# Will this change to a Trainium2 kernel pass its check?

The kernel runs 3 model parts in a row (gptneo, yuan, nllbd) on the 8 cores of one Trainium2 chip. It is written with Tile and Bass and kept as a source tree under src/, which a build step joins into one file. The check builds it, runs it in the instruction-level simulator with the race detector on, and compares the outputs with a reference. The source before the change passes.

## The change

~~~diff
--- a/src/common/env.py
+++ b/src/common/env.py
@@ -1,6 +1,7 @@
 from contextlib import ExitStack
 from concourse import mybir
 from src.common.arena import Arena
+from src.common.pipe import Pipe
 from src.common.stream import Stream
 BF16 = mybir.dt.bfloat16
 F32 = mybir.dt.float32
@@ -16,6 +17,7 @@
     def __enter__(self):
         self.arena = Arena(self.tc, self.stack)
         self.stream = Stream(self.tc)
+        self.pipe = Pipe(self.tc)
         return self
     def __exit__(self, *exc):
         return self.stack.__exit__(*exc)
--- a/src/common/layout.py
+++ b/src/common/layout.py
@@ -32,17 +32,17 @@
     **{f"w_o_{i}": (128 * K + 4 * K * i, 4 * K, "keys2", "crossout") for i in range(2)},
     "mix_t": (125 * K + 512, 512, "values", "crossout"),
     "yo_part0": (32 * K, 2 * K, "part", "sum1"),
-    "yo_part1": (34 * K, 2 * K, "crossout", "final"),
+    "yo_part1": (34 * K, 2 * K, "crossfold", "final"),
     **{f"w_o3_{i}": (64 * K + 8 * K * i, 8 * K, "values", "selfmix") for i in range(2)},
     **{f"w_co3_{i}": (80 * K + 8 * K * i, 8 * K, "part", "crossmix") for i in range(2)},
     "w_up3": (96 * K, 8 * K, "part", "mlp"),
     "w_down3": (104 * K, 8 * K, "part", "mlp"),
     **{f"w_att3_{i}": (136 * K + 2 * K * i, 2 * K, "values", "cross") for i in range(4)},
-    **{f"w_att3_{i}": (160 * K + 2 * K * (i - 4), 2 * K, "values", "ln2") for i in (4, 5)},
-    "mem": (152 * K, 6 * K, "values", "memory"),
-    "mem_t": (118 * K, 6 * K, "memory", "ln2"),
-    "kc_t": (124 * K, 768, "cross", "crossmix"),
-    "vc": (124 * K + 768, 768, "cross", "crossmix"),
+    **{f"w_att3_{i}": (160 * K + 2 * K * (i - 4), 2 * K, "keys3", "ln1") for i in (4, 5)},
+    "mem": (152 * K, 6 * K, "keys3", "memory"),
+    "mem_t": (118 * K, 6 * K, "memory", "ln1"),
+    "kc_t": (124 * K, 768, "self", "cross"),
+    "vc": (124 * K + 768, 768, "self", "crossmix"),
     "rows3": (164 * K, 6 * K, "probs", "final"),
     "xn3": (0, 2 * K, "self", "mlp"),
     "h3": (2 * K, 2 * K, "self", "mlp"),
@@ -60,7 +60,7 @@
     "wf3_0": (170 * K, 2 * K, "part", "selfproj"),
     "wf3_1": (172 * K, 2 * K, "part", "selfproj"),
     "wf3_2": (174 * K, 2 * K, "part", "selfproj"),
-    "wf3_3": (158 * K, 2 * K, "cross", "cross"),
+    "wf3_3": (158 * K, 2 * K, "crossfold", "cross"),
     "wf3_up": (40 * K, 8 * K, "crossout", "mlp"),
     "x_blk": (203 * K, 512, "load", "sum0"),
     "y0_blk": (203 * K + 512, 512, "sum0", "qkv"),
@@ -124,8 +124,8 @@
     "mix": (3, 1, "values", "part"),
     "yo0": (4, 1, "part", "part"),
     "yo1": (5, 1, "part", "part"),
-    "yo2": (3, 1, "crossout", "crossout"),
-    "yo3": (4, 1, "crossout", "crossout"),
+    "yo2": (0, 1, "crossfold", "crossfold"),
+    "yo3": (1, 1, "crossfold", "crossfold"),
     "mem_t0": (0, 1, "memory", "memory"),
     "mem_t1": (1, 1, "memory", "memory"),
     "mem_t2": (4, 1, "memory", "memory"),
@@ -145,14 +145,14 @@
     "s3_1": (1, 1, "selfmix", "selfmix"),
     "p3_t": (2, 1, "selfmix", "selfmix"),
     "mix3": (3, 1, "selfmix", "selfmix"),
-    "fold_cq": (2, 1, "cross", "cross"),
+    "fold_cq": (3, 1, "crossfold", "crossfold"),
     "mem_t0": (0, 1, "memory", "memory"),
     "mem_t1": (1, 1, "memory", "memory"),
     "mem_t2": (2, 1, "memory", "memory"),
-    "kc": (0, 1, "ln2", "cross"),
-    "vc": (1, 1, "ln2", "cross"),
-    "c_t0": (2, 1, "ln2", "ln2"),
-    "c_t1": (3, 1, "ln2", "ln2"),
+    "kc": (6, 1, "ln1", "self"),
+    "vc": (7, 1, "ln1", "self"),
+    "c_t0": (2, 1, "cross", "cross"),
+    "c_t1": (3, 1, "cross", "cross"),
     "cq": (4, 1, "cross", "cross"),
     "cs_0": (2, 1, "crossmix", "crossmix"),
     "cs_1": (3, 1, "crossmix", "crossmix"),
@@ -172,8 +172,9 @@
     "warm_self": (5, 1, "self", "selfproj"),
     "warm_soft": (4, 1, "selfmix", "selfmix"),
     "warm_mix": (4, 1, "crossfold", "crossfold"),
+    "warm_ln2": (4, 1, "ln2", "ln2"),
     "warm_cmix": (1, 1, "crossout", "crossout"),
-    "warm_csoft": (1, 1, "crossmix", "crossmix"),
+    "warm_csoft": (1, 1, "cross", "crossmix"),
     "warm_ln3": (4, 1, "ln3", "ln3"),
     "warm_last": (2, 1, "final", "final"),
 }
--- a/src/common/pipe.py
+++ b/src/common/pipe.py
@@ -1,16 +1,17 @@
 ENGINES = ("dve", "act")
+SETS = 3
 class Step:
     def __init__(self, bank, fill, turn, empty, ready, out):
         self.bank, self.fill, self.turn, self.empty, self.ready, self.out = bank, fill, turn, empty, ready, out
 class Pipe:
-    def __init__(self, env, name, sets=2):
-        self.env, self.name, self.runs = env, name, 0
-        alloc = env.tc.alloc_semaphore
-        self.sets = [{e: alloc(f"{name}_{e}{i}") for e in ("pe", *ENGINES)} for i in range(sets)]
-    def run(self, steps, reads, empty_reads=()):
-        nc, sem = self.env.nc, self.sets[self.runs % len(self.sets)]
+    def __init__(self, tc):
+        self.tc, self.nc, self.runs = tc, tc.nc, 0
+        self.sets = [{e: tc.alloc_semaphore(f"pipe_{e}{i}") for e in ("pe", *ENGINES)} for i in range(SETS)]
+        self.thin_sem = tc.alloc_semaphore("thin")
+    def run(self, name, steps, reads, empty_reads=()):
+        nc, sem = self.nc, self.sets[self.runs % SETS]
         self.runs += 1
-        with self.env.tc.tile_critical(name=f"{self.name}{self.runs}", done=self._done(sem, steps, reads, empty_reads)):
+        with self.tc.tile_critical(name=f"{name}_{self.runs}", done=self._done(sem, steps, reads, empty_reads)):
             for step in steps:
                 step.fill().then_inc(sem["pe"], 1)
             seen = {0: -1, 1: -1}
@@ -19,6 +20,10 @@
                     (nc.scalar if step.turn else nc.vector).wait_ge(sem["pe"], step.ready + 1)
                     seen[step.turn] = step.ready
                 step.empty().then_inc(sem[ENGINES[step.turn]], 1)
+    def thin(self, name, body, tiles):
+        self.runs += 1
+        with self.tc.tile_critical(name=f"{name}_{self.runs}", done={(self.thin_sem, 1): [t[:] for t in tiles]}):
+            body().then_inc(self.thin_sem, 1)
     @staticmethod
     def _done(sem, steps, reads, empty_reads):
         done = {(sem["pe"], len(steps)): [t[:] for t in reads]}
--- a/src/common/stream.py
+++ b/src/common/stream.py
@@ -1,11 +1,14 @@
-RING = 8
+RING = 6
+SMALL = 3
 SHORT = 1024
 class Stream:
     def __init__(self, tc):
         self.tc, self.nc = tc, tc.nc
         self.sems = [tc.alloc_semaphore(f"stream{i}") for i in range(RING)]
-        self.count = 0
-        self.groups = 0
+        self.small_sems = {
+            swdge: [tc.alloc_semaphore(f"small{'_pool' * swdge}{i}") for i in range(SMALL)] for swdge in (False, True)
+        }
+        self.count, self.groups = 0, 0
     def load(self, tile, src, dst=None, longest=None):
         self.loads(tile, [(tile[:] if dst is None else dst, src)], longest)
     def loads(self, tile, pairs, longest=None):
@@ -17,7 +20,7 @@
     def hold(self, tile):
         self.nc.sync.keepalive_nop([self.nc.sync.lower_ap(tile[:])])
     def group(self, tile, pairs, engine):
-        sem = self.tc.alloc_semaphore(f"small{self.groups}")
+        sem = self.small_sems[engine is self.nc.gpsimd][self.groups % SMALL]
         self.groups += 1
         with self.tc.tile_critical(name=f"small{self.groups}", done={(sem, 16 * len(pairs)): [tile[:]]}):
             for dst, src in pairs:
--- a/src/common/thin.py
+++ /dev/null
@@ -1,9 +0,0 @@
-class Thin:
-    def __init__(self, env, name):
-        self.env, self.name, self.runs = env, name, 0
-        self.sem = env.tc.alloc_semaphore(name)
-    def run(self, body, tiles):
-        self.runs += 1
-        with self.env.tc.tile_critical(name=f"{self.name}{self.runs}", done={(self.sem, 1): [t[:] for t in tiles]}):
-            body().then_inc(self.sem, 1)
-
--- a/src/gptneo/down.py
+++ b/src/gptneo/down.py
@@ -1,6 +1,6 @@
 from functools import partial
 from src.common.env import P
-from src.common.pipe import Pipe, Step
+from src.common.pipe import Step
 from src.common.turn import copy
 from src.gptneo.config import D, MT
 def run(env, hid):
@@ -18,6 +18,6 @@
     def empty(n):
         return copy(env, n, part[:, n * 512 : (n + 1) * 512], banks[n][:])
     steps = [Step(banks[n], partial(fill, n), n % 2, partial(empty, n), n, part) for n in range(4)]
-    Pipe(env, "down", 1).run(steps, [*env.w_down, *hid])
+    env.pipe.run("down", steps, [*env.w_down, *hid])
     return part
 
--- a/src/gptneo/up.py
+++ b/src/gptneo/up.py
@@ -1,6 +1,6 @@
 from functools import partial
 from src.common.env import ACT, P
-from src.common.pipe import Pipe, Step
+from src.common.pipe import Step
 from src.gptneo.config import KT, MT
 def run(env, k, h):
     nc = env.nc
@@ -22,6 +22,6 @@
             out=hid[m][:], in_=banks[m // 4][:, m % 4, :], func=ACT.Gelu_apprx_tanh, bias=bias[:, m : m + 1]
         )
     steps = [Step(banks[m // 4], partial(fill, m), 1, partial(empty, m), m // 4 * 4 + 3, hid[m]) for m in range(MT)]
-    Pipe(env, "up", 1).run(steps, [*env.w_up, h], [k.vecs1.tile])
+    env.pipe.run("up", steps, [*env.w_up, h], [k.vecs1.tile])
     return hid
 
--- a/src/nllbd/cross.py
+++ b/src/nllbd/cross.py
@@ -1,5 +1,5 @@
 from src.common.warm import warm
-from src.nllbd import attend, memory
+from src.nllbd import attend
 from src.nllbd import fold as folding
 from src.nllbd.config import KT
 def fold(env, k):
@@ -9,10 +9,10 @@
     folding.biases(env, "fold_cq", [(env.w_att[3], 0)], row, k.vecs3["nllbd_b_cq"], k.bias_cq)()
 def run(env, k, xch, res, mem):
     h = attend.normed(env, k, [bank[:] for bank, _ in res], ("c_t0", "c_t1"))
-    fold(env, k)
+    warm(env, k, "warm_csoft", 2)
     q = attend.project_t(env, "cq", env.w_cq3, h)
     q_t = attend.queries(env, k, q, k.bias_cq)
-    memory.store(env, k, mem)
+    warm(env, k, "warm_csoft", 2)
     s = attend.scores(env, k, ("cs_0", "cs_1"), q_t, mem.k_t)
     warm(env, k, "warm_csoft", 4)
     p_t = attend.probabilities(env, k, s, "cp_t")
--- a/src/nllbd/memory.py
+++ b/src/nllbd/memory.py
@@ -1,6 +1,6 @@
 from functools import partial
 from src.common.env import BF16, P
-from src.common.pipe import Pipe, Step
+from src.common.pipe import Step
 from src.common.turn import copy, scale_shift
 from src.nllbd.config import KT, MEM, RT
 class Memory:
@@ -17,7 +17,7 @@
     def empty(r):
         return copy(env, r, out.turned[:, :, r * P : (r + 1) * P], banks[r][:])
     steps = [Step(banks[r], partial(fill, r), r % 2, partial(empty, r), r, out.turned) for r in range(RT)]
-    Pipe(env, "memory", 1).run(steps, [env.mem, k.ident])
+    env.pipe.run("memory", steps, [env.mem, k.ident])
     return out
 def keys_values(env, k, mem):
     nc = env.nc
--- a/src/nllbd/mlp.py
+++ b/src/nllbd/mlp.py
@@ -1,6 +1,6 @@
 from functools import partial
 from src.common.env import ACT, ALU, P
-from src.common.pipe import Pipe, Step
+from src.common.pipe import Step
 from src.common.turn import copy
 from src.nllbd import attend
 from src.nllbd import fold as folding
@@ -35,7 +35,7 @@
             return env.nc.scalar.activation(out=hid[m][:], in_=acc, func=ACT.Relu, bias=bias)
         return env.nc.vector.tensor_scalar(out=hid[m][:], in0=acc, scalar1=bias, scalar2=0.0, op0=ALU.add, op1=ALU.max)
     steps = [Step(banks[m // 2], partial(fill, m), m // 2, partial(empty, m), m // 2 * 2 + 1, hid[m]) for m in range(MT)]
-    Pipe(env, "mlp_up", 1).run(steps, [env.w_upf3, h], [k.stat])
+    env.pipe.run("mlp_up", steps, [env.w_upf3, h], [k.stat])
     return hid
 def _down(env, k, res_b, hid):
     nc = env.nc
@@ -53,6 +53,6 @@
     def empty(c):
         return copy(env, c, part[:, c * 512 : (c + 1) * 512], banks[c][:])
     steps = [Step(banks[c], partial(fill, c), c, partial(empty, c), c, part) for c in range(2)]
-    Pipe(env, "mlp_down", 1).run(steps, [res_b, *hid, env.w_down3, k.ones_8, k.ident_8, k.rows3])
+    env.pipe.run("mlp_down", steps, [res_b, *hid, env.w_down3, k.ones_8, k.ident_8, k.rows3])
     return part
 
--- a/src/nllbd/weights.py
+++ b/src/nllbd/weights.py
@@ -19,21 +19,24 @@
     k.vecs3 = Vectors(env, "vecs3", [("nllbd_" + n, width) for n, width in VECS], queue)
     k.rows3 = env.sbuf("rows3", [1, 3, D])
     env.stream.group(k.rows3, [(k.rows3[:, i, :], row(n)) for i, n in enumerate(("b_o", "b_co", "b_down"))], queue)
-def first(env):
+def memory(env):
     env.w_att = [env.sbuf(f"w_att3_{i}", [P, KT, P]) for i in range(len(ATT))]
-    _attention(env, "w_q", "w_k", "w_v")
     env.mem = env.sbuf("mem", [P, RT, D])
     env.stream.load(env.mem, env.ins["nllbd_mem"][:, :].rearrange("(r p) d -> p r d", p=P))
+    _attention(env, "w_ck", "w_cv")
+def first(env):
+    _attention(env, "w_q", "w_k", "w_v")
+    env.w_o3 = [_rows_half(env, "w_o", "w_o3", 0)]
 def second(env, arrived):
     env.stream.hold(arrived)
-    env.w_o3 = [_rows_half(env, "w_o", "w_o3", half) for half in range(2)]
+    env.w_o3.append(_rows_half(env, "w_o", "w_o3", 1))
+    _attention(env, "w_cq")
+    outproj.load(env, 1)
 def third(env, arrived):
     env.stream.hold(arrived)
-    _attention(env, "w_ck", "w_cv", "w_cq")
+    env.w_co3 = [_rows_half(env, "w_co", "w_co3", half) for half in range(2)]
     env.w_up3 = env.sbuf("w_up3", [P, KT, HID])
     env.stream.load(env.w_up3, _rows(env, "w_up"))
-    env.w_co3 = [_rows_half(env, "w_co", "w_co3", half) for half in range(2)]
-    outproj.load(env, 1)
 def fourth(env, arrived):
     env.stream.hold(arrived)
     env.w_down3 = env.sbuf("w_down3", [P, MT, D])
--- a/src/schedule.py
+++ b/src/schedule.py
@@ -39,6 +39,7 @@
         qkv.turn(env, k, q)
         cache.turn(6)
         qkv.operand(env, k, q)
+        nllbd_weights.memory(env)
         outproj.load(env, 0)
         for c in (6, 7):
             vals.load(c)
@@ -64,22 +65,26 @@
         mem = memory.turn(env, k)
         y1, stats = outproj.total(env, k, xch, sent0, 0)
         selfattn.fold_biases(env, k)
-        warm(env, k, "warm_ln1", 14)
+        memory.keys_values(env, k, mem)
+        warm(env, k, "warm_ln1", 6)
         nllbd_weights.second(env, xch.rx["yuan_y0"])
         h = selfattn.norm(env, k, y1, stats)
+        memory.store(env, k, mem)
         res, heads = selfattn.run(env, k, xch, y1, h)
         nllbd_weights.third(env, heads)
         env.stream.store(env.outs[1][:, 0:1024].rearrange("p (r f) -> p r f", f=128), y1)
-        warm(env, k, "warm_mix", 9)
+        warm(env, k, "warm_mix", 3)
+        part1 = outproj.partial_sums(env, mix, 1)
+        cross.fold(env, k)
+        warm(env, k, "warm_mix", 5)
         selfattn.finish(env, k, res, heads)
-        memory.keys_values(env, k, mem)
+        sent1 = outproj.send(xch, part1, 1)
+        warm(env, k, "warm_ln2", 9)
         heads = cross.run(env, k, xch, res, mem)
         nllbd_weights.fourth(env, heads)
-        part1 = outproj.partial_sums(env, mix, 1)
         mlp.fold(env, k)
-        warm(env, k, "warm_cmix", 3)
+        warm(env, k, "warm_cmix", 7)
         cross.finish(env, k, res, heads)
-        sent1 = outproj.send(xch, part1, 1)
         warm(env, k, "warm_ln3", 9)
         h = mlp.norm(env, k, res)
         y1b, _ = outproj.total(env, k, xch, sent1, 1)
--- a/src/yuan/keys.py
+++ b/src/yuan/keys.py
@@ -1,6 +1,6 @@
 from functools import partial
 from src.common.env import BF16, P
-from src.common.pipe import Pipe, Step
+from src.common.pipe import Step
 from src.common.stream import SHORT
 from src.common.turn import copy
 from src.yuan.config import CHUNK, CHUNKS, E, G, SUB, U
@@ -13,7 +13,6 @@
         self.env, self.k = env, k
         self.src = groups_of(env.ins["yuan_k_past"])
         self.raw, self.k_t = {}, []
-        self.pipe = Pipe(env, "keys")
     def load(self, c):
         raw = self.raw[c] = self.env.sbuf(f"k_raw{c}", [P, CHUNK, U, E])
         flat, src = raw[:].rearrange("p i u e -> p i (u e)"), self.src[:, c * CHUNK : (c + 1) * CHUNK, :]
@@ -29,7 +28,7 @@
             n = c * CHUNK + i
             bank = self.env.psum(f"k_t{n % 4}", [P, G, U, SUB], BF16)
             steps.append(Step(bank, partial(self._fill, bank, c, i), ENGINES[n % 8], partial(self._empty, bank, k_t, n), i, k_t))
-        self.pipe.run(steps, [self.raw[c], self.k.ident])
+        self.env.pipe.run("keys", steps, [self.raw[c], self.k.ident])
     def _fill(self, bank, c, i):
         for u in range(U):
             last = self.env.nc.tensor.transpose(bank[:, :, u, :], self.raw[c][:, i, u, :], self.k.ident[:])
--- a/src/yuan/outproj.py
+++ b/src/yuan/outproj.py
@@ -3,7 +3,7 @@
 from src.common.combine import sum_blocks
 from src.common.env import BF16, F32, P
 from src.common.norm import row_stats
-from src.common.pipe import Pipe, Step
+from src.common.pipe import Step
 from src.common.turn import copy
 from src.yuan.config import HEADS
 def load(env, half):
@@ -25,7 +25,7 @@
     def empty(n):
         return copy(env, n, part[:, n * 512 : (n + 1) * 512], banks[n][:])
     steps = [Step(banks[n], partial(fill, n), n, partial(empty, n), n, part) for n in range(2)]
-    Pipe(env, f"yo{half}", 1).run(steps, [mix, w])
+    env.pipe.run(f"yo{half}", steps, [mix, w])
     return part
 def own_columns(env, y0):
     nc = env.nc
--- a/src/yuan/probs.py
+++ b/src/yuan/probs.py
@@ -1,6 +1,6 @@
 from functools import partial
 from src.common.env import ACT, ALU, AXIS, F32, P
-from src.common.pipe import Pipe, Step
+from src.common.pipe import Step
 from src.common.softmax import exp_row, minus_max
 from src.common.turn import copy
 from src.common.warm import warm
@@ -66,5 +66,5 @@
         out = blk[:, 2 * b : 2 * b + 2, :, :].rearrange("p u i (a h) -> p u (i a) h", h=HEADS)
         return copy(env, b, out, banks[b][:].rearrange("p u h b -> p u b h"))
     steps = [Step(banks[b], partial(fill, b), b % 2, partial(empty, b), b, blk) for b in range(U // 2)]
-    Pipe(env, "probs", 1).run(steps, [k.spread, k.ident])
+    env.pipe.run("probs", steps, [k.spread, k.ident])
 
--- a/src/yuan/scores.py
+++ b/src/yuan/scores.py
@@ -1,11 +1,9 @@
 from src.common.env import P
-from src.common.thin import Thin
 from src.yuan.config import CHUNK, G, HEADS, SEQS
 class Scores:
     def __init__(self, env, q, keys):
         self.env, self.q, self.keys = env, q, keys
         self.s_t = env.psum("s_t", [P, HEADS, P])
-        self.thin = Thin(env, "scores")
     def chunk(self, c):
         k_t, q_t = self.keys.k_t[c], self.q.q_t
         def body():
@@ -16,5 +14,5 @@
                         self.s_t[:, head, b : b + 1], k_t[:, i, g, :], q_t[:, head, b : b + 1], start=True, stop=True
                     )
             return last
-        self.thin.run(body, [k_t, q_t, self.s_t])
+        self.env.pipe.thin("scores", body, [k_t, q_t, self.s_t])
 
--- a/src/yuan/values.py
+++ b/src/yuan/values.py
@@ -1,6 +1,5 @@
 from functools import partial
 from src.common.env import P
-from src.common.thin import Thin
 from src.yuan.config import CHUNK, CHUNKS, E, GROUPS, HEADS, SEQS, U
 from src.yuan.keys import groups_of
 class Values:
@@ -19,9 +18,8 @@
             nc.tensor.matmul(
                 by_head[:, head, :], p.pv[:, head, :], self.k.ident[:], start=head == 0, stop=False, skip_group_check=True
             )
-        thin = Thin(self.env, "values")
         for c in range(CHUNKS):
-            thin.run(partial(self._chunk, mix, p, c), [self.raw[c], p.blk, mix])
+            self.env.pipe.thin("values", partial(self._chunk, mix, p, c), [self.raw[c], p.blk, mix])
         mix_t = self.env.sbuf("mix_t", [P, HEADS, P])
         nc.vector.tensor_copy(out=mix_t[:], in_=by_head)
         return mix_t
~~~

## Review

The change moves tiles in the layout, shares semaphores in Pipe and Stream, and reorders the schedule. This call reads src/schedule.py: in what order do the calls stand?

~~~text
$ cat -n src/schedule.py | sed -n '1,80p'
1	from src.common import consts, exchange
2	from src.common.warm import prepare, warm
3	from src.gptneo import combine, down, prologue, up
4	from src.nllbd import cross, final, memory, mlp, selfattn
5	from src.nllbd import weights as nllbd_weights
6	from src.yuan import keys, outproj, probs, qkv, scores, values
7	def run(env):
8	    with env.tc.manual_schedule(), exchange.Exchange(env) as xch:
9	        k = consts.loads(env)
10	        cache = keys.Keys(env, k)
11	        vals = values.Values(env, k)
12	        prologue.loads(env)
13	        for c in range(3):
14	            cache.load(c)
15	        qkv.loads(env)
16	        consts.own_columns(env, k)
17	        consts.build(env, k)
18	        prepare(env, k)
19	        h = prologue.norm(env, k)
20	        k.vecs1.finish(k)
21	        consts.trig(env, k)
22	        hid = up.run(env, k, h)
23	        part = down.run(env, hid)
24	        for c in (3, 4):
25	            cache.load(c)
26	        parts = combine.send(env, xch, part)
27	        for c in range(3):
28	            cache.turn(c)
29	        for c in (5, 6, 7):
30	            cache.load(c)
31	        y0 = combine.total(env, k, xch, parts)
32	        for c in (3, 4):
33	            cache.turn(c)
34	        for c in range(6):
35	            vals.load(c)
36	        cache.turn(5)
37	        q = qkv.project(env, k, y0)
38	        qkv.scale(env, k, q)
39	        qkv.turn(env, k, q)
40	        cache.turn(6)
41	        qkv.operand(env, k, q)
42	        outproj.load(env, 0)
43	        for c in (6, 7):
44	            vals.load(c)
45	        outproj.own_columns(env, y0)
46	        probs.prepare(env, k)
47	        sc = scores.Scores(env, q, cache)
48	        for c in range(6):
49	            sc.chunk(c)
50	        cache.turn(7)
51	        qkv.new_token(env, k, q)
52	        for c in (6, 7):
53	            sc.chunk(c)
54	        nllbd_weights.first(env)
55	        env.stream.store(env.outs[0][:, :], y0[:].rearrange("p r f -> p (r f)"))
56	        p = probs.run(env, k, q, sc.s_t)
57	        nllbd_weights.small(env, k)
58	        mix = vals.run(p)
59	        part0 = outproj.partial_sums(env, mix, 0)
60	        sent0 = outproj.send(xch, part0, 0)
61	        k.gains3.finish()
62	        selfattn.fold_weights(env, k)
63	        k.vecs3.finish(k)
64	        mem = memory.turn(env, k)
65	        y1, stats = outproj.total(env, k, xch, sent0, 0)
66	        selfattn.fold_biases(env, k)
67	        warm(env, k, "warm_ln1", 14)
68	        nllbd_weights.second(env, xch.rx["yuan_y0"])
69	        h = selfattn.norm(env, k, y1, stats)
70	        res, heads = selfattn.run(env, k, xch, y1, h)
71	        nllbd_weights.third(env, heads)
72	        env.stream.store(env.outs[1][:, 0:1024].rearrange("p (r f) -> p r f", f=128), y1)
73	        warm(env, k, "warm_mix", 9)
74	        selfattn.finish(env, k, res, heads)
75	        memory.keys_values(env, k, mem)
76	        heads = cross.run(env, k, xch, res, mem)
77	        nllbd_weights.fourth(env, heads)
78	        part1 = outproj.partial_sums(env, mix, 1)
79	        mlp.fold(env, k)
80	        warm(env, k, "warm_cmix", 3)
~~~

The schedule shows calls in order under a manual schedule, with no phase names. This call reads src/common/layout.py: which bytes and phase spans does each tile have before the change?

~~~text
$ cat -n src/common/layout.py | sed -n '1,80p'
1	K = 1024
2	STAGES = (
3	    "load", "norm", "up", "down", "keys0", "sum0", "keys1", "qkv", "rope", "keys2", "keys3", "probs", "values", "part", "memory", "sum1",
4	    "ln1", "self", "selfproj", "selfmix", "crossfold", "ln2", "cross", "crossmix", "crossout", "ln3", "mlp", "mlpout", "final",
5	)
6	BUFFERS = {
7	    **{f"g_up{i}": (8 * K * i, 8 * K, "load", "up") for i in range(4)},
8	    **{f"g_down{i}": (32 * K + 8 * K * i, 8 * K, "load", "down") for i in range(4)},
9	    "x0": (104 * K, 2 * K, "load", "norm"),
10	    "x1": (106 * K, 2 * K, "load", "norm"),
11	    "xn": (108 * K, 4 * K, "norm", "norm"),
12	    "h": (112 * K, 4 * K, "norm", "up"),
13	    **{f"g_hid{m}": (116 * K + 256 * m, 256, "up", "down") for m in range(8)},
14	    "part": (118 * K, 4 * K, "down", "sum0"),
15	    **{f"w_{n}": (128 * K + 8 * K * i, 8 * K, "load", "qkv") for i, n in enumerate("qkv")},
16	    "y0_t": (112 * K, 4 * K, "qkv", "qkv"),
17	    "sq_junk": (116 * K, 4 * K, "qkv", "qkv"),
18	    "qk_s": (136 * K, 2 * K, "rope", "keys3"),
19	    "qk_cos": (138 * K, 2 * K, "rope", "keys3"),
20	    "qk_sin": (140 * K, 2 * K, "rope", "keys3"),
21	    "qk_rot": (142 * K, 2 * K, "rope", "keys3"),
22	    **{f"k_raw{i}": (152 * K + 8 * K * i, 8 * K, "load", "keys0") for i in range(3)},
23	    **{f"k_raw{i}": (56 * K - 8 * K * (i - 3), 8 * K, "keys0", "keys1") for i in (3, 4)},
24	    **{f"k_raw{i}": (152 * K + 8 * K * (i - 5), 8 * K, "sum0", "keys3" if i == 7 else "keys2") for i in (5, 6, 7)},
25	    **{f"k_t{i}": (64 * K + 8 * K * i, 8 * K, "keys0" if i < 5 else "keys1" if i < 6 else "rope", "keys3") for i in range(8)},
26	    "s_t": (112 * K, 1 * K, "probs", "probs"),
27	    "p": (113 * K, 1 * K, "probs", "probs"),
28	    "spread": (148 * K, 4 * K, "rope", "probs"),
29	    "p_blk": (118 * K, 4 * K, "probs", "values"),
30	    "zeros": (205 * K + 544, 1 * K, "load", "final"),
31	    **{f"v_raw{i}": (8 * K * i, 8 * K, "qkv", "values") for i in range(8)},
32	    **{f"w_o_{i}": (128 * K + 4 * K * i, 4 * K, "keys2", "crossout") for i in range(2)},
33	    "mix_t": (125 * K + 512, 512, "values", "crossout"),
34	    "yo_part0": (32 * K, 2 * K, "part", "sum1"),
35	    "yo_part1": (34 * K, 2 * K, "crossout", "final"),
36	    **{f"w_o3_{i}": (64 * K + 8 * K * i, 8 * K, "values", "selfmix") for i in range(2)},
37	    **{f"w_co3_{i}": (80 * K + 8 * K * i, 8 * K, "part", "crossmix") for i in range(2)},
38	    "w_up3": (96 * K, 8 * K, "part", "mlp"),
39	    "w_down3": (104 * K, 8 * K, "part", "mlp"),
40	    **{f"w_att3_{i}": (136 * K + 2 * K * i, 2 * K, "values", "cross") for i in range(4)},
41	    **{f"w_att3_{i}": (160 * K + 2 * K * (i - 4), 2 * K, "values", "ln2") for i in (4, 5)},
42	    "mem": (152 * K, 6 * K, "values", "memory"),
43	    "mem_t": (118 * K, 6 * K, "memory", "ln2"),
44	    "kc_t": (124 * K, 768, "cross", "crossmix"),
45	    "vc": (124 * K + 768, 768, "cross", "crossmix"),
46	    "rows3": (164 * K, 6 * K, "probs", "final"),
47	    "xn3": (0, 2 * K, "self", "mlp"),
48	    "h3": (2 * K, 2 * K, "self", "mlp"),
49	    "q3_t": (4 * K, 256, "self", "cross"),
50	    "k3_t": (4 * K + 256, 256, "self", "self"),
51	    "v3": (4 * K + 512, 256, "self", "selfmix"),
52	    "mix3": (4 * K + 768, 256, "selfmix", "crossmix"),
53	    "p3": (5 * K, 3 * K, "self", "crossmix"),
54	    "pn3": (8 * K, 1536, "self", "crossmix"),
55	    "pt3": (10 * K, 1536, "selfmix", "crossmix"),
56	    **{f"hid3_{m}": (12 * K + 256 * m, 256, "mlp", "mlpout") for m in range(4)},
57	    "part3": (13 * K, 2 * K, "mlp", "final"),
58	    "blk3": (15 * K, 256, "final", "final"),
59	    "res_b": (16 * K, 2 * K, "mlp", "mlp"),
60	    "wf3_0": (170 * K, 2 * K, "part", "selfproj"),
61	    "wf3_1": (172 * K, 2 * K, "part", "selfproj"),
62	    "wf3_2": (174 * K, 2 * K, "part", "selfproj"),
63	    "wf3_3": (158 * K, 2 * K, "cross", "cross"),
64	    "wf3_up": (40 * K, 8 * K, "crossout", "mlp"),
65	    "x_blk": (203 * K, 512, "load", "sum0"),
66	    "y0_blk": (203 * K + 512, 512, "sum0", "qkv"),
67	    "y0_own": (203 * K, 512, "qkv", "final"),
68	    "y1_blk0": (204 * K, 288, "sum1", "sum1"),
69	    "y1_blk1": (204 * K + 288, 256, "sum1", "final"),
70	    "v_new": (206 * K + 544, 1 * K, "qkv", "probs"),
71	    "q_bf": (144 * K, 512, "rope", "keys3"),
72	    "q_t": (204 * K + 544, 512, "qkv", "keys3"),
73	    "pv_new": (122 * K, 512, "probs", "values"),
74	    "dot_junk": (144 * K + 512, 512, "rope", "keys3"),
75	    "stat": (205 * K + 32, 256, "load", "final"),
76	    "rx_gptneo_parts": (176 * K, 4 * K, "load", "final"),
77	    "rx_gptneo_y": (180 * K, 4 * K, "load", "final"),
78	    "rx_yuan_parts0": (184 * K, 2 * K, "load", "final"),
79	    "rx_yuan_y0": (186 * K, 2 * K + 192, "load", "final"),
80	    "rx_yuan_parts1": (188 * K + 256, 2 * K, "load", "final"),
~~~

This call reads the second part of src/common/layout.py: which PSUM banks does each tile have?

~~~text
$ cat -n src/common/layout.py | sed -n '81,160p'
81	    "rx_yuan_y1": (190 * K + 256, 2 * K, "load", "final"),
82	    "rx_nllbd_self": (192 * K + 256, 2 * K, "load", "final"),
83	    "rx_nllbd_cross": (194 * K + 256, 2 * K, "load", "final"),
84	    "rx_nllbd_parts": (196 * K + 256, 2 * K, "load", "final"),
85	    "rx_nllbd_y": (198 * K + 256, 2 * K, "load", "final"),
86	    "ident": (200 * K + 256, 256, "load", "final"),
87	    "ident_f": (200 * K + 512, 512, "load", "final"),
88	    "ident_8": (205 * K + 288, 256, "load", "final"),
89	    "ones": (201 * K, 256, "load", "final"),
90	    "ones_8": (201 * K + 256, 256, "load", "final"),
91	    "causal": (201 * K + 512, 256, "load", "final"),
92	    "place": (201 * K + 768, 32, "load", "probs"),
93	    "vecs1": (201 * K + 800, 32, "load", "up"),
94	    "vecs3": (201 * K + 832, 64, "load", "final"),
95	    "gains": (202 * K, 192, "load", "final"),
96	    "gains3": (202 * K + 192, 192, "load", "final"),
97	    "trig": (202 * K + 384, 512, "load", "rope"),
98	    "row_down": (122 * K, 512, "load", "sum0"),
99	    "vec_rows1": (122 * K + 512, 256, "load", "load"),
100	    "gains_b": (122 * K + 768, 96, "load", "load"),
101	    "trig_b": (123 * K, 256, "load", "load"),
102	    "vec_rows3": (148 * K, 256, "values", "part"),
103	    "gains3_b": (207 * K + 544, 96, "probs", "ln3"),
104	}
105	BANKS = {
106	    "vec_t1": (2, 1, "load", "load"),
107	    "trig_t": (3, 1, "load", "load"),
108	    "vec_t3": (0, 1, "part", "part"),
109	    "x_t0": (0, 1, "norm", "norm"),
110	    "x_t1": (1, 1, "norm", "norm"),
111	    "up0": (2, 1, "up", "up"),
112	    "up1": (3, 1, "up", "up"),
113	    **{f"down{i}": (4 + i, 1, "down", "down") for i in range(4)},
114	    **{f"k_t{i}": (4 + i, 1, "keys0", "keys3") for i in range(4)},
115	    "y0": (0, 1, "sum0", "sum0"),
116	    "h_t0": (0, 1, "qkv", "qkv"),
117	    "h_t1": (1, 1, "qkv", "qkv"),
118	    "qk": (2, 1, "qkv", "rope"),
119	    "v": (3, 1, "qkv", "keys3"),
120	    "q_t": (0, 1, "rope", "rope"),
121	    "s_t": (0, 1, "keys2", "probs"),
122	    "s": (1, 1, "probs", "probs"),
123	    **{f"p_t{i}": ((4, 5, 6, 7)[i], 1, "probs", "probs") for i in range(4)},
124	    "mix": (3, 1, "values", "part"),
125	    "yo0": (4, 1, "part", "part"),
126	    "yo1": (5, 1, "part", "part"),
127	    "yo2": (3, 1, "crossout", "crossout"),
128	    "yo3": (4, 1, "crossout", "crossout"),
129	    "mem_t0": (0, 1, "memory", "memory"),
130	    "mem_t1": (1, 1, "memory", "memory"),
131	    "mem_t2": (4, 1, "memory", "memory"),
132	    "kc": (5, 1, "ln2", "cross"),
133	    "vc": (2, 1, "ln2", "cross"),
134	    "y1": (3, 1, "sum1", "sum1"),
135	    "res0": (6, 1, "selfmix", "mlp"),
136	    "res1": (7, 1, "selfmix", "mlp"),
137	    "res2": (5, 1, "selfmix", "mlp"),
138	    "fold_qkv": (2, 1, "ln1", "ln1"),
139	    "x3_t0": (0, 1, "self", "self"),
140	    "x3_t1": (1, 1, "self", "self"),
141	    "q3": (2, 1, "selfproj", "selfproj"),
142	    "k3": (3, 1, "selfproj", "selfproj"),
143	    "v3": (4, 1, "selfproj", "selfproj"),
144	    "s3_0": (0, 1, "selfmix", "selfmix"),
145	    "s3_1": (1, 1, "selfmix", "selfmix"),
146	    "p3_t": (2, 1, "selfmix", "selfmix"),
147	    "mix3": (3, 1, "selfmix", "selfmix"),
148	    "fold_cq": (2, 1, "cross", "cross"),
149	    "mem_t0": (0, 1, "memory", "memory"),
150	    "mem_t1": (1, 1, "memory", "memory"),
151	    "mem_t2": (2, 1, "memory", "memory"),
152	    "kc": (0, 1, "ln2", "cross"),
153	    "vc": (1, 1, "ln2", "cross"),
154	    "c_t0": (2, 1, "ln2", "ln2"),
155	    "c_t1": (3, 1, "ln2", "ln2"),
156	    "cq": (4, 1, "cross", "cross"),
157	    "cs_0": (2, 1, "crossmix", "crossmix"),
158	    "cs_1": (3, 1, "crossmix", "crossmix"),
159	    "cp_t": (4, 1, "crossmix", "crossmix"),
160	    "cmix": (0, 1, "crossmix", "crossmix"),
~~~

The tables give spans: mem at 152K and w_att3_4 and w_att3_5 at 160K and 162K would start in keys3, where k_raw5 and k_raw6 lie until keys2. The meaning of the spans is not yet shown. This call reads src/common/arena.py: how does the arena place a tile, and does it use the spans to order the reuse of bytes?

~~~text
$ cat -n src/common/arena.py | sed -n '1,80p'
1	from src.common.layout import BANKS, BUFFERS, STAGES
2	BANK = 2048
3	SIZE = {"float32": 4, "bfloat16": 2}
4	def check():
5	    order = {s: i for i, s in enumerate(STAGES)}
6	    rows = [("sbuf", n, *r) for n, r in BUFFERS.items()] + [("psum", n, *r) for n, r in BANKS.items()]
7	    for i, (kind, name, at, size, first, last) in enumerate(rows):
8	        assert order[first] <= order[last], name
9	        for kind2, name2, at2, size2, first2, last2 in rows[:i]:
10	            bytes_meet = kind == kind2 and at < at2 + size2 and at2 < at + size
11	            lives_meet = order[first] <= order[last2] and order[first2] <= order[last]
12	            assert not (bytes_meet and lives_meet), f"{name} and {name2} share {kind} bytes while both live"
13	class Arena:
14	    def __init__(self, tc, stack):
15	        check()
16	        self._sbuf = stack.enter_context(tc.sbuf_pool(name="arena", bufs=1))
17	        self._psum = stack.enter_context(tc.psum_pool(name="banks", bufs=1))
18	    def sbuf(self, name, shape, dtype):
19	        at, size = BUFFERS[name][:2]
20	        need = SIZE[dtype.name] if hasattr(dtype, "name") else 4
21	        for n in shape[1:]:
22	            need *= n
23	        assert need <= size, f"{name} needs {need} bytes, the plan has {size}"
24	        return self._sbuf.tile(list(shape), dtype, name=name, tag=name, offset=at)
25	    def psum(self, name, shape, dtype):
26	        bank = BANKS[name][0]
27	        return self._psum.tile(list(shape), dtype, name=name, tag=name, offset=bank * BANK)
~~~

The arena check asserts that spans of shared bytes do not meet. The change moves the loads of src/nllbd/weights.py between first, second and third, and adds a memory function. What does each loader allocate?

~~~text
$ cat -n src/nllbd/weights.py | sed -n '1,60p'
1	from src.common.consts import Gains, Vectors
2	from src.common.env import P
3	from src.yuan import outproj
4	from src.nllbd.config import ATT, D, GAINS, HID, KT, MT, RT, VECS
5	def _rows(env, name):
6	    return env.ins["nllbd_" + name][:, :].rearrange("(p j) n -> p j n", p=P)
7	def _attention(env, *names):
8	    for name in names:
9	        i = ATT.index(name)
10	        env.stream.load(env.w_att[i], _rows(env, name))
11	def _rows_half(env, name, tile, half):
12	    t = env.sbuf(f"{tile}_{half}", [P, KT // 2, D])
13	    rows = env.ins["nllbd_" + name][:, :].rearrange("(r p) n -> p r n", p=P)
14	    env.stream.load(t, rows[:, half * KT // 2 : (half + 1) * KT // 2, :])
15	    return t
16	def small(env, k):
17	    queue, row = env.nc.gpsimd, lambda name: env.ins["nllbd_" + name][:].rearrange("(o n) -> o n", o=1)
18	    k.gains3 = Gains(env, "gains3", [("nllbd_" + n, KT) for n in GAINS], queue)
19	    k.vecs3 = Vectors(env, "vecs3", [("nllbd_" + n, width) for n, width in VECS], queue)
20	    k.rows3 = env.sbuf("rows3", [1, 3, D])
21	    env.stream.group(k.rows3, [(k.rows3[:, i, :], row(n)) for i, n in enumerate(("b_o", "b_co", "b_down"))], queue)
22	def first(env):
23	    env.w_att = [env.sbuf(f"w_att3_{i}", [P, KT, P]) for i in range(len(ATT))]
24	    _attention(env, "w_q", "w_k", "w_v")
25	    env.mem = env.sbuf("mem", [P, RT, D])
26	    env.stream.load(env.mem, env.ins["nllbd_mem"][:, :].rearrange("(r p) d -> p r d", p=P))
27	def second(env, arrived):
28	    env.stream.hold(arrived)
29	    env.w_o3 = [_rows_half(env, "w_o", "w_o3", half) for half in range(2)]
30	def third(env, arrived):
31	    env.stream.hold(arrived)
32	    _attention(env, "w_ck", "w_cv", "w_cq")
33	    env.w_up3 = env.sbuf("w_up3", [P, KT, HID])
34	    env.stream.load(env.w_up3, _rows(env, "w_up"))
35	    env.w_co3 = [_rows_half(env, "w_co", "w_co3", half) for half in range(2)]
36	    outproj.load(env, 1)
37	def fourth(env, arrived):
38	    env.stream.hold(arrived)
39	    env.w_down3 = env.sbuf("w_down3", [P, MT, D])
40	    env.stream.load(env.w_down3, env.ins["nllbd_w_down"][:, :].rearrange("(m p) n -> p m n", p=P))
~~~

A first hazard: line 23 of weights.py allocates all six w_att3 tiles, and the changed memory() would do so before cache.turn(7) and qkv.new_token, while qk_s to qk_rot hold 136K to 144K. Does src/yuan/qkv.py still access those tiles in new_token?

~~~text
$ cat -n src/yuan/qkv.py | sed -n '1,80p'
1	from src.common.env import ACT, ALU, BF16, F32, P
2	from src.common.norm import rms_scale
3	from src.common.stream import SHORT
4	from src.common.turn import turn_columns
5	from src.yuan.config import D, EPS, HEADS, KT, SCALE
6	class Query:
7	    pass
8	def loads(env):
9	    env.w_qkv = []
10	    for n in "qkv":
11	        w = env.sbuf("w_" + n, [P, KT, 256])
12	        env.stream.load(w, env.ins["yuan_w_" + n][:, :].rearrange("(p j) n -> p j n", p=P), longest=SHORT)
13	        env.w_qkv.append(w)
14	def project(env, k, y0):
15	    nc = env.nc
16	    flat = y0[:].rearrange("p r f -> p (r f)")
17	    junk = env.sbuf("sq_junk", [P, D])
18	    h = env.sbuf("y0_t", [P, KT, P])
19	    turn_columns(env, k, h, flat, ("h_t0", "h_t1"), k.gains["yuan_g_a"])
20	    rstd, rstd_q = rms_scale(env, k.stat, junk[:], flat, D, EPS, SCALE)
21	    qk, v = env.psum("qk", [P, 512]), env.psum("v", [P, 256])
22	    for j in range(KT):
23	        for acc, w in zip((qk[:, 0:256], qk[:, 256:512], v[:]), env.w_qkv):
24	            first = j == 0 and w is not env.w_qkv[1]
25	            nc.tensor.matmul(acc, h[:, j, :], w[:, j, :], start=first, stop=j == KT - 1, skip_group_check=True)
26	    out = Query()
27	    out.qk, out.v_acc, out.rstd, out.rstd_q = qk, v, rstd, rstd_q
28	    return out
29	def scale(env, k, out):
30	    out.s = env.sbuf("qk_s", [P, 4, 2, 64], F32)
31	    flat = out.s[:].rearrange("p h c e -> p (h c e)")
32	    for at, rstd in ((0, out.rstd_q), (256, out.rstd)):
33	        env.nc.scalar.activation(out=flat[:, at : at + 256], in_=out.qk[:, at : at + 256], func=ACT.Copy, scale=rstd)
34	def turn(env, k, out):
35	    nc = env.nc
36	    cos, sin = env.sbuf("qk_cos", [P, 4, 2, 64], F32), env.sbuf("qk_sin", [P, 4, 2, 64], F32)
37	    for i, t in enumerate((cos, sin)):
38	        trig = k.trig[:, i, :].unsqueeze(1).to_broadcast([P, 8, 64])
39	        nc.vector.tensor_tensor(
40	            out=t[:].rearrange("p h c e -> p (h c) e"), in0=out.s[:].rearrange("p h c e -> p (h c) e"), in1=trig,
41	            op=ALU.mult,
42	        )
43	    out.rot = env.sbuf("qk_rot", [P, 4, P], F32)
44	    nc.vector.tensor_tensor(out=out.rot[:, :, 0:64], in0=cos[:, :, 0, :], in1=sin[:, :, 1, :], op=ALU.subtract)
45	    nc.vector.tensor_tensor(out=out.rot[:, :, 64:128], in0=cos[:, :, 1, :], in1=sin[:, :, 0, :], op=ALU.add)
46	    out.q = env.sbuf("q_bf", [P, HEADS, P])
47	    nc.vector.tensor_copy(out=out.q[:], in_=out.rot[:, 0:2, :])
48	def operand(env, k, out):
49	    nc = env.nc
50	    turned = env.psum("q_t", [P, HEADS, P], BF16)
51	    for head in range(HEADS):
52	        nc.tensor.transpose(turned[:, head, :], out.q[:, head, :], k.ident[:])
53	    out.q_t = env.sbuf("q_t", [P, HEADS, P])
54	    nc.vector.tensor_copy(out=out.q_t[:], in_=turned[:])
55	def new_token(env, k, out):
56	    nc = env.nc
57	    out.v = env.sbuf("v_new", [P, HEADS, P], F32)
58	    nc.vector.tensor_scalar(
59	        out=out.v[:].rearrange("p h e -> p (h e)"), in0=out.v_acc[:], scalar1=out.rstd, scalar2=None, op0=ALU.mult
60	    )
61	    s_new = k.stat[:, 32:34]
62	    dots = env.sbuf("dot_junk", [P, P], F32)
63	    for head in range(HEADS):
64	        nc.vector.tensor_tensor_reduce(
65	            out=dots[:], in0=out.rot[:, head, :], in1=out.rot[:, 2 + head, :], scale=1.0, scalar=0.0, op0=ALU.mult,
66	            op1=ALU.add, accum_out=s_new[:, head : head + 1],
67	        )
68	    out.s_new_minus = k.stat[:, 56:58]
69	    nc.vector.tensor_scalar(out=out.s_new_minus, in0=s_new, scalar1=-1.0, scalar2=None, op0=ALU.mult)
~~~

The other side of that hazard lies in Tile: what happens when a tile is allocated at an offset where an older tile still has accesses to come. Which lines in docs describe overlapping offsets, release and the slot wait?

~~~text
$ grep -rnE 'offset=|overlap|releas.*(last|alloc|access)' docs
(library or docs, not printed)
~~~

Further hazards are the counts of the shared semaphores (pipe sets, thin, small rings). Which lines in docs say how a done map clears or offsets its semaphores when bodies share one?

~~~text
$ grep -rnE 'done=|done map|`done`' docs
(library or docs, not printed)
~~~

The search pointed to docs/trainium-docs/programming-models/02-tile.md line 48; new_token in qkv.py reads qk_rot after the place where memory() would allocate w_att3_3 on the same 142K. Does the wait follow the order of allocation or the order of the first write?

~~~text
$ cat -n docs/trainium-docs/programming-models/02-tile.md | sed -n '44,72p'
(library or docs, not printed)
~~~

The search also pointed to lines 118 to 160 of docs/trainium-docs/programming-models/02-tile.md on critical bodies. What waits guard the shared pipe, thin and small semaphores, and what must an increment from an earlier body have done?

~~~text
$ cat -n docs/trainium-docs/programming-models/02-tile.md | sed -n '116,166p'
(library or docs, not printed)
~~~

Lines 48 and 147 to 157 of 02-tile.md say the order of first writes decides the wait, and that shared counts start at entry with increments held behind the earlier section. Hazards left: small rings, k.stat columns. Where do src lines touch these?

~~~text
$ grep -rnE '\.group\(|Pipe\(|Thin\(|Gains\(|Vectors\(|k\.stat|[^_]stat\[|alloc_semaphore|layer_stats|finish_stats|row_stats' src
src/gptneo/down.py:21:    Pipe(env, "down", 1).run(steps, [*env.w_down, *hid])
src/gptneo/prologue.py:2:from src.common.norm import layer_stats, normalize
src/gptneo/prologue.py:21:    stats = layer_stats(env, k.stat, chunks, EPS)
src/gptneo/up.py:25:    Pipe(env, "up", 1).run(steps, [*env.w_up, h], [k.vecs1.tile])
src/nllbd/selfattn.py:11:    k.bias_qkv = k.stat[:, 52:55]
src/nllbd/cross.py:7:    k.bias_cq = k.stat[:, 47:48]
src/nllbd/mlp.py:12:    k.bias_up = k.stat[:, 48:52]
src/nllbd/mlp.py:38:    Pipe(env, "mlp_up", 1).run(steps, [env.w_upf3, h], [k.stat])
src/nllbd/mlp.py:56:    Pipe(env, "mlp_down", 1).run(steps, [res_b, *hid, env.w_down3, k.ones_8, k.ident_8, k.rows3])
src/nllbd/memory.py:20:    Pipe(env, "memory", 1).run(steps, [env.mem, k.ident])
src/nllbd/weights.py:18:    k.gains3 = Gains(env, "gains3", [("nllbd_" + n, KT) for n in GAINS], queue)
src/nllbd/weights.py:19:    k.vecs3 = Vectors(env, "vecs3", [("nllbd_" + n, width) for n, width in VECS], queue)
src/nllbd/weights.py:21:    env.stream.group(k.rows3, [(k.rows3[:, i, :], row(n)) for i, n in enumerate(("b_o", "b_co", "b_down"))], queue)
src/nllbd/attend.py:2:from src.common.norm import finish_stats, layer_stats, normalize
src/nllbd/attend.py:7:    stats = layer_stats(env, k.stat, chunks, EPS) if parts is None else finish_stats(env, k.stat, parts, EPS)
src/nllbd/attend.py:35:    stat = lambda at, head: k.stat[:, at + head : at + head + 1]
src/common/norm.py:4:    env.nc.gpsimd.tensor_tensor(out=x, in0=x, in1=stat[:, 63:64], op=ALU.pow)
src/common/norm.py:5:def row_stats(env, out, x):
src/common/norm.py:7:def layer_stats(env, stat, chunks, eps):
src/common/norm.py:9:    parts = stat[:, 0 : 6 * n].rearrange("p (n s) -> p n s", s=6)
src/common/norm.py:11:        row_stats(env, parts[:, i, :], chunk)
src/common/norm.py:12:    return finish_stats(env, stat, parts, eps)
src/common/norm.py:13:def finish_stats(env, stat, parts, eps):
src/common/norm.py:15:    nc.vector.bn_aggr(out=stat[:, 24:26], in_=parts)
src/common/norm.py:16:    mean, rstd, shift = stat[:, 24:25], stat[:, 26:27], stat[:, 27:28]
src/common/norm.py:17:    nc.vector.tensor_scalar(out=rstd, in0=stat[:, 25:26], scalar1=eps, scalar2=None, op0=ALU.add)
src/common/norm.py:35:    total, rstd, scaled = stat[:, 28:29], stat[:, 29:30], stat[:, 30:31]
src/common/pipe.py:8:        alloc = env.tc.alloc_semaphore
src/common/stream.py:6:        self.sems = [tc.alloc_semaphore(f"stream{i}") for i in range(RING)]
src/common/stream.py:20:        sem = self.tc.alloc_semaphore(f"small{self.groups}")
src/common/consts.py:14:class Gains(Table):
src/common/consts.py:18:        env.stream.group(
src/common/consts.py:24:class Vectors(Table):
src/common/consts.py:29:        env.stream.group(
src/common/consts.py:42:    k.gains = Gains(env, "gains", (("gptneo_g_m", 16), ("gptneo_b_m", 16), ("yuan_g_a", 16)), nc.scalar)
src/common/consts.py:43:    k.vecs1 = Vectors(env, "vecs1", (("gptneo_b_up", 8),), nc.scalar)
src/common/consts.py:45:    env.stream.group(
src/common/consts.py:49:    env.stream.group(k.row_down, [(k.row_down[:], ins["gptneo_b_down"][:].rearrange("(o n) -> o n", o=1))], nc.scalar)
src/common/consts.py:53:    k.stat = env.sbuf("stat", [P, 64], F32)
src/common/consts.py:54:    nc.vector.memset(k.stat[:, 63:64], -0.5)
(55 lines in all)
~~~

The changed cross.fold writes bias_cq to k.stat column 47 before attend.normed runs layer_stats on k.stat, where the old order was the reverse. norm.py with three res chunks writes columns 0 to 17 and 24 to 27, so column 47 survives attend.normed. Line 166 of 02-tile.md announces duties of the kernel itself. Which of them could the shared semaphores break?

~~~text
$ cat -n docs/trainium-docs/programming-models/02-tile.md | sed -n '166,186p'
(library or docs, not printed)
~~~

The engine of the group at line 45 of src/common/consts.py was not shown, so that point stays open, as does the slot step at tile() time. The printed lines otherwise show plan spans, shared counts and k.stat columns without a conflict.

## Verdict

1. The change moves tiles and calls, and shares the semaphores of Pipe, thin and small loads.
2. Placement: arena.py line 12 refuses meeting spans on shared bytes. mem (152K) and w_att3_4, w_att3_5 (160K to 164K) start in keys3, after k_raw5 and k_raw6 end in keys2; schedule.py turns 5 and 6 precede the load. kc and vc take banks 6 and 7 until self, and res0 and res1 start in selfmix. yo2, yo3 and fold_cq meet no live bank.
3. Allocation of w_att3_3 (142K) precedes the qk_rot reads in qkv.py line 65; 02-tile.md line 48 orders by first write, and its load comes in second(). When the slot is taken was not read, so this is the weightiest risk; it likely holds.
4. Counts: lines 147 and 157 start values at entry and hold increments behind the earlier section, so sharing likely costs only time. Item 8 forbids other increments on a GpSimd DMA semaphore; weights.py gives three consecutive groups on three slots. The engine at consts.py line 45 is open, likely scalar.
5. bias_cq is column 47; layer_stats with three chunks writes 0 to 17, then 24 to 27.

Forecast: passes.

## The check

~~~text
tile_stack_gptneo_yuan_nllbd.py: 35 modules, 1363 lines
Relative error of output 0 in the simulator: 2.730e-03
Relative error of output 1 in the simulator: 4.047e-03
Relative error of output 2 in the simulator: 6.751e-03
1 passed
~~~

## What the pass rests on

The pass confirmed the answer, but it does not show which order matters. kc and vc now lie in banks 6 and 7, which res0 and res1 take inside selfattn.run, and memory.store is the last use of both. What does the check say when memory.store comes right after selfattn.run?

The call memory.store before selfattn.run in src/schedule.py guards banks 6 and 7: it reads kc and vc there before res0 and res1 are written. Placed after selfattn.run, the vector copy of vc stands behind the vector work of attend.probabilities, which feeds PE transposes behind the first matmul into res1. That matmul must wait for the last use of vc, and the copies of pt3 on the vector engine wait for those transposes, so a cycle of waits should stop the build.

~~~diff
--- a/src/schedule.py
+++ b/src/schedule.py
@@ -69,8 +69,8 @@
         warm(env, k, "warm_ln1", 6)
         nllbd_weights.second(env, xch.rx["yuan_y0"])
         h = selfattn.norm(env, k, y1, stats)
+        res, heads = selfattn.run(env, k, xch, y1, h)
         memory.store(env, k, mem)
-        res, heads = selfattn.run(env, k, xch, y1, h)
         nllbd_weights.third(env, heads)
         env.stream.store(env.outs[1][:, 0:1024].rearrange("p (r f) -> p r f", f=128), y1)
         warm(env, k, "warm_mix", 3)
~~~

Deadlock at the build: Tile's scheduler reports a wait for the tile slot of res0 or res1 on bank 6 or 7, which kc or vc still holds, and the 8 cores do not run.

~~~text
tile_stack_gptneo_yuan_nllbd.py: 35 modules, 1363 lines
E   concourse.bass_interp.DeadlockException: Deadlock detected!
E   Tile res1_2090 (needed by I-2096, InstMatmult from src/nllbd/selfattn.py:34) is waiting for a slot of tag 'res1' (without tag= or offset=, a tile's tag is its name) of pool 'banks' (bufs=1); live tiles on the bytes of that tag's free slots: vc_1969.
E   If tiles on the same bytes must be live at the same time, give one of them other bytes, for example with offset= or a larger ring window.
Core 0 deadlocked waiting for tile slot res1_2090 (space=PSUM, bytes=262144, tag=Some("res1_banks_98")) in I-2096
(cores stuck: [0]; every core's waits and its program are in check.log)
1 failed
~~~

## Why

The changed kernel passed. In src/common/layout.py its kc and vc take PSUM banks 6 and 7, which res0 and res1 take later, and src/schedule.py calls memory.store before selfattn.run. With those two calls swapped, Tile's scheduler stopped at the build: res1, needed by the matmul at src/nllbd/selfattn.py line 34, waited for a slot on bytes where vc was still live. That run bears out this order for vc; the message does not print the waits that kept vc live, and the run does not isolate kc, the shared semaphores, the moved loads or the earlier send of part1. In the source before the change and in the version that passed, memory.store stands ahead of the next tile on the bank of vc; with it behind selfattn.run, the build deadlocked.

Read before the verdict: src/schedule.py:1-80, src/common/layout.py:1-80, src/common/layout.py:81-160, src/common/arena.py:1-80, src/nllbd/weights.py:1-60, src/yuan/qkv.py:1-80, docs/trainium-docs/programming-models/02-tile.md:44-72, docs/trainium-docs/programming-models/02-tile.md:116-166, docs/trainium-docs/programming-models/02-tile.md:166-186.
